# Will this change to a Trainium2 kernel pass its check?

The kernel runs 3 model parts in a row (whispe, codegen350, persimmon) on the 8 cores of one Trainium2 chip. It is written with Tile and Bass and kept as a source tree under src/, which a build step joins into one file. The check builds it, runs it in the instruction-level simulator with the race detector on, and compares the outputs with a reference. The source before the change passes.

## The change

~~~diff
--- a/src/common/quadnorm.py
+++ b/src/common/quadnorm.py
@@ -14,7 +14,7 @@
     S, m = K.sem, K.mem
     K.pe.wait_ge(S.cmb, q + 1)
     K.pe.matmul(chain_bank(K, q)[:, 256:258], lhsT=m.quad[:].rearrange("k j t -> k (j t)"), rhs=m.mv[:, q, :], start=True, stop=True).then_inc(S.cmo, 1)
-def finish(K, q, src, gain=None, bias=None):
+def finish(K, q, src, gain=None, bias=None, tables=None):
     S, m = K.sem, K.mem
     mom = chain_bank(K, q)[:, 256:258]
     cent, out, var, rstd = m.cent[:, q % 2, :], m.hq[:, q % 2, :], m.var[:, q : q + 1], m.rstd[:, q : q + 1]
@@ -25,6 +25,8 @@
     K.pool.wait_ge(S.vr, q + 1)
     K.pool.tensor_tensor(out=rstd, in0=var, in1=m.half[:], op=ALU.pow).then_inc(S.pw, 1)
     if gain is not None:
+        if tables:
+            K.dve.wait_ge(*tables)
         K.dve.scalar_tensor_tensor(out=cent, in0=src, scalar=mom[:, 0:1], in1=gain, op0=ALU.subtract, op1=ALU.mult).then_inc(S.dv, 1)
         K.dve.wait_ge(S.dv, DV0 + 4 * q + 4)
     K.dve.wait_ge(S.pw, q + 1)
--- a/src/whispe/oproj.py
+++ b/src/whispe/oproj.py
@@ -44,7 +44,5 @@
     quadnorm.read(K, b, m.z[:, b, :])
 def finish(K, b):
     m = K.mem
-    if b == 0:
-        K.dve.wait_ge(K.sem.tq4, 2)
-    quadnorm.finish(K, b, m.z[:, b, :], m.tableq[:, 0, :], m.tableq[:, 1, :])
+    quadnorm.finish(K, b, m.z[:, b, :], m.tableq[:, 0, :], m.tableq[:, 1, :], tables=(K.sem.tq4, 2))
 
--- a/src/whispe/order.py
+++ b/src/whispe/order.py
@@ -62,13 +62,14 @@
                 if b == 0:
                     K.pe.wait_ge(K.sem.colv, 2)
                 scores.maxima_row(K, HEADS, b + 1, b + 1, bank=7)
+            if (b, k) == (2, 5):
+                vectors.quad_tables(K)
             if (b, k) == (2, 2):
                 oproj.turn(K, 0)
             if (b, k) == (2, 3):
                 oproj.project(K, 0)
         softmax.values(K, HEADS, b, b, 4)
         if b == 2:
-            vectors.quad_tables(K)
             quadnorm.combine(K, 0)
             oproj.finish(K, 0)
         softmax.values(K, HEADS, b, b, 5)
~~~

## Review

The change moves vectors.quad_tables to an earlier slot and moves the tq4 wait inside quadnorm.finish. Where are quad_tables, tq4 and tableq set and used over the whole of src/?

~~~text
$ grep -rnE 'quad_tables|tq4|tableq|tq\b' src
src/common/arena.py:39:    ("vecq", [128, 256], BF), ("spread", [128, 128], BF), ("tableq", [128, 4, 256], BF),
src/common/vectors.py:29:def quad_tables(K):
src/common/vectors.py:36:        K.act.copy(out=m.tableq[:, a : a + 2, :], in_=m.bank(a, 2).rearrange("p (a c) -> p a c", a=2)[:, :, 0:256]).then_inc(S.tq4, 1)
src/common/quadnorm.py:32:        K.dve.wait_ge(S.tq, q - 1)
src/common/quadnorm.py:43:    t.then_inc(S.tq, 1)
src/common/quadnorm.py:44:    K.act.wait_ge(S.tq, q + 1)
src/common/sems.py:7:    dv cmb cmo vr pw hq tq hs
src/common/sems.py:10:    small col colv tab tp4 tq4
src/whispe/order.py:71:            vectors.quad_tables(K)
src/whispe/order.py:82:    K.pe.wait_ge(K.sem.tq4, 2)
src/whispe/oproj.py:48:        K.dve.wait_ge(K.sem.tq4, 2)
src/whispe/oproj.py:49:    quadnorm.finish(K, b, m.z[:, b, :], m.tableq[:, 0, :], m.tableq[:, 1, :])
src/codegen350/norm.py:7:    quadnorm.finish(K, 3 + b, m.y[:, b, :], m.tableq[:, 2, :], m.tableq[:, 3, :])
~~~

The grep showed quad_tables defined at src/common/vectors.py line 29, called at src/whispe/order.py line 71, with tq4 waits at order.py line 82 and oproj.py line 48. What does the order file place around the old and new slots?

~~~text
$ cat -n src/whispe/order.py | sed -n '1,80p'
1	from src.codegen350 import norm as next_norm
2	from src.codegen350 import tables
3	from src.common import consts, exchange, quadnorm, scores, softmax, vectors
4	from src.persimmon import fuse
5	from src.whispe import ffn, first_scores, norm_in, oproj, out, qkv
6	from src.whispe.config import HEADS
7	def heads(K):
8	    K.act.preload_act_table_set("exp_and_others")
9	    keep_columns = vectors.first_columns(K)
10	    consts.warm(K, 44, 6)
11	    stats(K, 0)
12	    for i in (0, 1):
13	        norm_in.normalize(K, i)
14	        norm_in.turn(K, i)
15	    keep_columns()
16	    consts.warm(K, 12, 6)
17	    stats(K, 1)
18	    norm_in.gain(K, 0)
19	    for i in (2, 3):
20	        norm_in.normalize(K, i)
21	        norm_in.turn(K, i)
22	    stats(K, 2)
23	    qkv.project(K, 0)
24	    norm_in.gain(K, 1)
25	    keep(K, 0)
26	    for i in (4, 5):
27	        norm_in.normalize(K, i)
28	        norm_in.turn(K, i)
29	    qkv.project(K, 1)
30	    norm_in.gain(K, 2)
31	    keep(K, 1)
32	    qkv.project_qk(K, 2)
33	    first_scores.part(K, 0)
34	    qkv.project_v(K, 2)
35	    keep(K, 2)
36	    exchange.hello(K)
37	    K.pe.wait_ge(K.sem.hevv, 4)
38	    first_scores.part(K, 1)
39	    K.pe.wait_ge(K.sem.qe, 9)
40	    consts.warm(K, 12, 0)
41	    scores.maxima_row(K, HEADS, 0, 0)
42	    scores.score_half(K, HEADS, 1, 1, 0)
43	    vectors.later_vectors(K)
44	    K.pe.wait_ge(K.sem.aug, 12)
45	def stats(K, b):
46	    for i in (2 * b, 2 * b + 1):
47	        norm_in.stats(K, i)
48	def keep(K, b):
49	    for x in range(3):
50	        qkv.keep(K, b, x)
51	def rounds(K):
52	    ahead = {(0, 1): (1, 1), (0, 4): (2, 0), (1, 1): (2, 1)}
53	    for b in range(3):
54	        for k in range(6):
55	            softmax.piece(K, HEADS, b, b, k)
56	            if k >= 2:
57	                softmax.values(K, HEADS, b, b, k - 2)
58	            if (b, k) in ahead:
59	                r, T = ahead[b, k]
60	                scores.score_half(K, HEADS, r, r, T)
61	            if (b, k) in ((0, 5), (1, 3)):
62	                if b == 0:
63	                    K.pe.wait_ge(K.sem.colv, 2)
64	                scores.maxima_row(K, HEADS, b + 1, b + 1, bank=7)
65	            if (b, k) == (2, 2):
66	                oproj.turn(K, 0)
67	            if (b, k) == (2, 3):
68	                oproj.project(K, 0)
69	        softmax.values(K, HEADS, b, b, 4)
70	        if b == 2:
71	            vectors.quad_tables(K)
72	            quadnorm.combine(K, 0)
73	            oproj.finish(K, 0)
74	        softmax.values(K, HEADS, b, b, 5)
75	        if b == 0:
76	            exchange.wait_hello(K)
77	        oproj.deal_mix(K, b)
78	def blocks(K):
79	    quadnorm.turn(K, 0, 0)
80	    oproj.turn(K, 1)
~~~

The grep showed that quad_tables copies from m.bank(a, 2) into m.tableq on the act queue. Which banks, inputs and waits does the whole of vectors.py use?

~~~text
$ cat -n src/common/vectors.py | sed -n '1,60p'
1	from src.common.kit import BF, row, rows_of
2	LANDED = 14 * 16
3	def small_loads(K):
4	    m, ins = K.mem, K.ins
5	    quads = ("whispe_g_m", "whispe_b_m", "codegen350_g_a", "codegen350_b_a")
6	    loads = [(m.vecq[rows_of(a)][0:4], ins[n].rearrange("(j c) -> j c", j=4)) for a, n in enumerate(quads)]
7	    at = 0
8	    for n in ("whispe_b_up", "codegen350_b_up", "persimmon_b_up", "persimmon_g_m", "persimmon_b_m"):
9	        src = ins[n].rearrange("(r c) -> r c", c=256)
10	        loads.append((m.vecb[at : at + src.shape[0]], src))
11	        at += src.shape[0]
12	    loads += [(m.bo1[:], row(ins["whispe_b_o"])), (m.bd12[0:1], row(ins["whispe_b_down"])), (m.bd12[32:33], row(ins["codegen350_b_down"]))]
13	    loads += [(t[:], ins["codegen350_" + n].rearrange("(i p) f -> p i f", p=128)) for t, n in ((m.rcos, "cos"), (m.rsin, "sin"))]
14	    for dst, src in loads:
15	        K.sp.dma_start(out=dst, in_=src).then_inc(K.sem.small, 16)
16	def columns(K, raw, n):
17	    out = K.mem.bank(7).bitcast(BF)
18	    for v in range(4):
19	        part = raw[:, v:256:2] if v < 2 else raw[:, 128 * (v - 2) : 128 * (v - 1)]
20	        ins = K.pe.transpose(out[:, 32 * v : 32 * v + n], part, K.mem.ident[0:n, 0:n])
21	    ins.then_inc(K.sem.col, 1)
22	    return out[:, 0:128].rearrange("p (v r) -> p v r", v=4)[:, :, 0:n]
23	def first_columns(K):
24	    src = columns(K, K.mem.veca, 9)
25	    def keep():
26	        K.dve.wait_ge(K.sem.col, 1)
27	        K.dve.tensor_copy(out=K.mem.cola[:], in_=src).then_inc(K.sem.colv, 1)
28	    return keep
29	def quad_tables(K):
30	    S, m = K.sem, K.mem
31	    K.pe.wait_ge(S.mx, 12)
32	    for a in range(4):
33	        K.pe.matmul(m.bank(a)[:, 0:256], lhsT=m.spread[rows_of(a)][0:4], rhs=m.vecq[rows_of(a)][0:4], start=True, stop=True).then_inc(S.tp4, 1)
34	    for a in (0, 2):
35	        K.act.wait_ge(S.tp4, a + 2)
36	        K.act.copy(out=m.tableq[:, a : a + 2, :], in_=m.bank(a, 2).rearrange("p (a c) -> p a c", a=2)[:, :, 0:256]).then_inc(S.tq4, 1)
37	def later_vectors(K):
38	    K.pe.wait_ge(K.sem.small, LANDED)
39	    src = columns(K, K.mem.vecb, 24)
40	    K.dve.wait_ge(K.sem.col, 2)
41	    K.dve.tensor_copy(out=K.mem.colb[:], in_=src).then_inc(K.sem.colv, 1)
~~~

vectors.py lines 29 to 36 showed pe writing banks 0 to 3 after mx reaches 12, and act copying them into tableq; order.py lines 54 to 69 showed the new slot falls before softmax.values(2, 4). Who reads and writes banks 0 to 3, and who increments mx, in softmax.py?

~~~text
$ cat -n src/common/softmax.py | sed -n '1,80p'
1	from src.common.kit import ACT, ALU
2	SCALE = 0.125
3	def piece(K, A, r, b, k):
4	    S, m, n, f = K.sem, K.mem, A.piece0[r] + k, A.first(b, k)
5	    bank = m.bank(4 + n % 2)
6	    if k == 0:
7	        K.pe.wait_ge(S.mq, r + 1)
8	    if n >= 2:
9	        K.pe.wait_ge(S.ex, n - 1)
10	    diagonal = A.causal and 128 * k >= 256 * b
11	    K.pe.matmul(bank[:, 0:256], lhsT=m.ident[:], rhs=m.qn[:, 0:256], start=True, stop=True)
12	    for h in range(2):
13	        at = 256 * h + f
14	        ins = K.pe.matmul(bank[:, at : 256 * h + 256], lhsT=m.ka[:, h, 128 * k : 128 * k + 128], rhs=m.qa[:, h, 256 * b + f : 256 * b + 256], start=True, stop=not diagonal)
15	        if diagonal:
16	            ins = K.pe.matmul(bank[:, at : at + 128], lhsT=m.ident[:], rhs=m.mask_kq[:], start=False, stop=True)
17	    ins.then_inc(S.s2, 1)
18	    K.act.wait_ge(S.s2, n + 1)
19	    if n >= 4:
20	        K.act.wait_ge(S.av, n - 3)
21	    both = bank.rearrange("k (h q) -> k h q", h=2)
22	    K.act.activation(out=m.pT[:, n % 4, :, f:256], in_=both[:, :, f:256], func=ACT.Exp, scale=SCALE).then_inc(S.ex, 1)
23	def values(K, A, r, b, k):
24	    S, m, n = K.sem, K.mem, A.piece0[r] + k
25	    bank = m.bank(A.mix_bank)
26	    K.pe.wait_ge(S.ex, n + 1)
27	    if k == 0 and r:
28	        K.pe.wait_ge(S.mix, r)
29	        if r == 4:
30	            K.pe.wait_ge(S.mg, 4)
31	    for T in range(2):
32	        if A.causal and 128 * k >= 256 * b + 128 * (T + 1):
33	            continue
34	        for h in range(2):
35	            ins = K.pe.matmul(
36	                bank[:, 65 * (2 * T + h) : 65 * (2 * T + h) + 65], lhsT=m.pT[:, n % 4, h, 128 * T : 128 * T + 128], rhs=m.v[:, k, h, :],
37	                start=(k, T, h) == (0, 0, 0), stop=k == A.chunks(b) - 1, skip_group_check=True,
38	            )
39	    ins.then_inc(S.av, 1)
40	def mix(K, A, r, b):
41	    S, m = K.sem, K.mem
42	    rows = m.bank(A.mix_bank)[:, 0:260].rearrange("q (g c) -> q g c", g=4)
43	    K.dve.wait_ge(S.av, A.piece0[r] + A.chunks(b))
44	    K.dve.reciprocal(out=m.rsum[:].unsqueeze(2), in_=rows[:, :, 64:65]).then_inc(S.rs, 1)
45	    K.dve.wait_ge(S.rs, r + 1)
46	    out = m.mix[:, r].rearrange("q T (h c) -> q (T h) c", h=2)
47	    K.dve.tensor_tensor(out=out, in0=rows[:, :, 0:64], in1=m.rsum[:].unsqueeze(2).broadcast_to([128, 4, 64]), op=ALU.mult).then_inc(S.mix, 1)
~~~

vectors.py showed the pe wait on mx 12 standing before the four table matmuls, and order.py showed oproj.turn(K, 0) and oproj.project(K, 0) at k 2 and 3 of round 2. Which banks, semaphores and engines do oproj.turn, project, deal_mix and finish use?

~~~text
$ cat -n src/whispe/oproj.py | sed -n '1,60p'
1	from src.common import quadnorm
2	from src.common.softmax import mix
3	from src.common.exchange import HERE, deal_tokens
4	from src.common.kit import ALU, BF, quarter, rows_of
5	from src.common.stream import landed
6	from src.whispe.config import HEADS, load
7	def deal_mix(K, b):
8	    S, m = K.sem, K.mem
9	    mix(K, HEADS, b, b)
10	    K.pool.wait_ge(S.mix, b + 1)
11	    deal_tokens(K, m.mixg[:, b], m.mix[:, b], S.r_mix[b])
12	def turn(K, b):
13	    S, m = K.sem, K.mem
14	    out = quadnorm.chain_bank(K, b).bitcast(BF)[:, 640:896]
15	    if b == 0:
16	        K.pe.wait_ge(S.mq, 3)
17	    elif b == 1:
18	        K.pe.wait_ge(S.mix, 3)
19	    else:
20	        K.pe.wait_ge(S.hs, 1)
21	    K.pe.wait_ge(S.r_mix[b], HERE)
22	    for s in range(8):
23	        ins = K.pe.transpose(out[:, 32 * s : 32 * s + 32], m.mixg[:, b, s, :], m.ident[0:32, 0:32])
24	    ins.then_inc(S.mt, 1)
25	    K.dve.wait_ge(S.mt, b + 1)
26	    K.dve.tensor_copy(out=m.mixgT[:, b % 2], in_=out.rearrange("p (s t) -> p s t", s=8)).then_inc(S.mg, 1)
27	def project(K, b):
28	    S, m, out = K.sem, K.mem, quadnorm.chain_bank(K, b)[:, 0:256]
29	    if b == 0:
30	        for j in range(4):
31	            K.dve.wait_ge(*landed(K, load(f"xq{j}")))
32	    K.pe.wait_ge(S.mg, b + 1)
33	    for j in range(4):
34	        K.pe.matmul(out[rows_of(j)], lhsT=m.ones[0:1, 0:32], rhs=m.bo1[0:1, quarter(j)], start=True, stop=False)
35	    for s in range(8):
36	        if b == 0 and s % 2 == 0:
37	            K.pe.wait_ge(*landed(K, load(f"wo{s // 2}")))
38	        for j in range(4):
39	            ins = K.pe.matmul(out[rows_of(j)], lhsT=m.mixgT[:, b % 2, s, :], rhs=m.wo1[:, s, quarter(j)], start=False, stop=s == 7)
40	    ins.then_inc(S.zp, 1)
41	    K.dve.wait_ge(S.zp, b + 1)
42	    K.dve.tensor_tensor(out=m.z[:, b, :], in0=out, in1=m.xq[:, b, :], op=ALU.add).then_inc(S.zc, 1)
43	    K.dve.wait_ge(S.zc, b + 1)
44	    quadnorm.read(K, b, m.z[:, b, :])
45	def finish(K, b):
46	    m = K.mem
47	    if b == 0:
48	        K.dve.wait_ge(K.sem.tq4, 2)
49	    quadnorm.finish(K, b, m.z[:, b, :], m.tableq[:, 0, :], m.tableq[:, 1, :])
~~~

order.py line 73 showed oproj.finish(K, 0) after quadnorm.combine, and the change moves the tq4 wait into quadnorm.finish. Which instructions on dve precede the gain branch in quadnorm.finish, and which of them read tableq?

~~~text
$ cat -n src/common/quadnorm.py | sed -n '1,60p'
1	from src.common.exchange import HERE, gather
2	from src.common.kit import ALU, BF, EPS
3	DV0 = 12
4	def chain_bank(K, q):
5	    return K.mem.bank(7 if q in (0, 2) else 6)
6	def read(K, q, src):
7	    S, st, mv = K.sem, K.mem.stat[:, q, :], K.mem.mv[:, q, :]
8	    K.dve.bn_stats(out=st, in_=src).then_inc(S.dv, 1)
9	    K.dve.wait_ge(S.dv, DV0 + 4 * q + 1)
10	    K.dve.bn_aggr(out=mv, in_=st).then_inc(S.dv, 1)
11	    K.dve.wait_ge(S.dv, DV0 + 4 * q + 2)
12	    K.dve.scalar_tensor_tensor(out=mv[:, 1:2], in0=mv[:, 0:1], scalar=mv[:, 0:1], in1=mv[:, 1:2], op0=ALU.mult, op1=ALU.add).then_inc(S.cmb, 1)
13	def combine(K, q):
14	    S, m = K.sem, K.mem
15	    K.pe.wait_ge(S.cmb, q + 1)
16	    K.pe.matmul(chain_bank(K, q)[:, 256:258], lhsT=m.quad[:].rearrange("k j t -> k (j t)"), rhs=m.mv[:, q, :], start=True, stop=True).then_inc(S.cmo, 1)
17	def finish(K, q, src, gain=None, bias=None):
18	    S, m = K.sem, K.mem
19	    mom = chain_bank(K, q)[:, 256:258]
20	    cent, out, var, rstd = m.cent[:, q % 2, :], m.hq[:, q % 2, :], m.var[:, q : q + 1], m.rstd[:, q : q + 1]
21	    K.dve.wait_ge(S.cmo, q + 1)
22	    K.dve.tensor_scalar(out=var, in0=mom[:, 0:1], scalar1=mom[:, 0:1], scalar2=mom[:, 1:2], op0=ALU.mult, op1=ALU.subtract).then_inc(S.dv, 1)
23	    K.dve.wait_ge(S.dv, DV0 + 4 * q + 3)
24	    K.dve.tensor_scalar(out=var, in0=var, scalar1=-1.0, scalar2=EPS, op0=ALU.mult, op1=ALU.add).then_inc(S.vr, 1)
25	    K.pool.wait_ge(S.vr, q + 1)
26	    K.pool.tensor_tensor(out=rstd, in0=var, in1=m.half[:], op=ALU.pow).then_inc(S.pw, 1)
27	    if gain is not None:
28	        K.dve.scalar_tensor_tensor(out=cent, in0=src, scalar=mom[:, 0:1], in1=gain, op0=ALU.subtract, op1=ALU.mult).then_inc(S.dv, 1)
29	        K.dve.wait_ge(S.dv, DV0 + 4 * q + 4)
30	    K.dve.wait_ge(S.pw, q + 1)
31	    if q >= 2:
32	        K.dve.wait_ge(S.tq, q - 1)
33	    if gain is not None:
34	        K.dve.scalar_tensor_tensor(out=out, in0=cent, scalar=rstd, in1=bias, op0=ALU.mult, op1=ALU.add).then_inc(S.hq, 1)
35	    else:
36	        K.dve.tensor_scalar(out=out, in0=src, scalar1=mom[:, 0:1], scalar2=rstd, op0=ALU.subtract, op1=ALU.mult).then_inc(S.hq, 1)
37	def turn(K, q, slot):
38	    S, m = K.sem, K.mem
39	    out = chain_bank(K, q).bitcast(BF)[:, 640:896]
40	    K.pe.wait_ge(S.hq, q + 1)
41	    for u in range(2):
42	        t = K.pe.transpose(out[:, 128 * u : 128 * u + 128], m.hq[:, q % 2, u:256:2], m.ident[:])
43	    t.then_inc(S.tq, 1)
44	    K.act.wait_ge(S.tq, q + 1)
45	    K.act.copy(out=m.hT[:, q, :], in_=out).then_inc(S.hs, 1)
46	    K.pool.wait_ge(S.hs, q + 1)
47	    gather(K, m.every[:, slot], m.hT[:, q, :], S.r_h[q])
48	def gathered(K, slot, c):
49	    j, u = divmod(c, 2)
50	    at = 32 * (4 * u + j)
51	    return K.mem.every[:, slot, :, at : at + 32]
52	def arrived(K, q):
53	    return K.sem.r_h[q], HERE
~~~

order.py lines 55 to 64 showed scores.score_half and scores.maxima_row interleaved with softmax.piece. Which banks do these functions write, and which semaphores guard them?

~~~text
$ cat -n src/common/scores.py | sed -n '1,80p'
1	from src.common.kit import ALU, AX, BF, block, heads
2	def score_half(K, A, r, b, T, banks=None, after=None):
3	    S, m, banks = K.sem, K.mem, banks or A.score_banks
4	    q0 = 256 * b + 128 * T
5	    top = q0 + 128 if A.causal else A.keys
6	    out = [m.bank(banks[h], 2 if A.keys > 512 else 1) for h in range(2)]
7	    K.pe.wait_ge(S.mx, 4 * r + 2 * T if after is None else after)
8	    spans = [(k, min(top, k + 512)) for k in range(0, top, 512)]
9	    for k0, k1 in spans:
10	        for h in range(2):
11	            last = not A.causal and k1 == top
12	            ins = K.pe.matmul(out[h][:, k0:k1], lhsT=m.qn[heads(h), q0 : q0 + 128], rhs=m.kn[heads(h), k0:k1], start=True, stop=not A.causal or k1 < top)
13	            if last:
14	                ins.then_inc(S.sc, 1)
15	    if A.causal:
16	        for h in range(2):
17	            K.pe.matmul(out[h][:, q0:top], lhsT=m.ident[:], rhs=m.mask_qk[:], start=False, stop=True).then_inc(S.sc, 1)
18	    K.dve.wait_ge(S.sc, 4 * r + 2 * T - 2)
19	    width = 1024 if A.keys > 512 else 512
20	    step = (banks[1] - banks[0]) * 512 // width
21	    first = banks[0] * 512 // width
22	    both = m.psum[:].rearrange("q (x k) -> q x k", k=width)[:, first : first + step + 1 : step, 0:top]
23	    K.dve.tensor_reduce(out=m.mcol[:, r % 2, T::2], in_=both, axis=AX.X, op=ALU.max, negate=True).then_inc(S.mx, 2)
24	def maxima_row(K, A, r, b, bank=None):
25	    S, m, n = K.sem, K.mem, A.piece0[r]
26	    out = m.bank(4 + n % 2 if bank is None else bank).bitcast(BF)[64:65, 0:512]
27	    K.pe.wait_ge(S.mx, 4 * r + 4)
28	    if n >= 2 and bank is None:
29	        K.pe.wait_ge(S.ex, n - 1)
30	    for i in range(4):
31	        ins = K.pe.transpose(out[:, 128 * i : 128 * i + 128], m.mcol[:, r % 2, i : i + 1], m.ident[:])
32	    ins.then_inc(S.mr, 1)
33	    K.act.wait_ge(S.mr, r + 1)
34	    K.act.copy(out=m.qa[64:65, :, block(b)], in_=out.rearrange("o (h q) -> o h q", h=2)).then_inc(S.mq, 1)
~~~

softmax.py showed pieces in banks 4 and 5 and values in A.mix_bank, scores.py the mx increments of 2 on dve, quadnorm.py that only the gain step and later touch tableq. Which values do the heads configurations set over the whole of src/?

~~~text
$ grep -rnE 'mix_bank|score_banks|piece0|Heads\(|HEADS =' src
src/common/scores.py:3:    S, m, banks = K.sem, K.mem, banks or A.score_banks
src/common/scores.py:25:    S, m, n = K.sem, K.mem, A.piece0[r]
src/common/softmax.py:4:    S, m, n, f = K.sem, K.mem, A.piece0[r] + k, A.first(b, k)
src/common/softmax.py:24:    S, m, n = K.sem, K.mem, A.piece0[r] + k
src/common/softmax.py:25:    bank = m.bank(A.mix_bank)
src/common/softmax.py:42:    rows = m.bank(A.mix_bank)[:, 0:260].rearrange("q (g c) -> q g c", g=4)
src/common/softmax.py:43:    K.dve.wait_ge(S.av, A.piece0[r] + A.chunks(b))
src/common/heads.py:6:    piece0: dict
src/common/heads.py:7:    score_banks: tuple
src/common/heads.py:8:    mix_bank: int
src/whispe/config.py:4:HEADS = Attention(keys=768, causal=False, piece0={0: 0, 1: 6, 2: 12}, score_banks=(0, 2), mix_bank=6)
src/codegen350/config.py:6:HEADS = Attention(keys=512, causal=True, piece0={3: 18, 4: 22}, score_banks=(2, 3), mix_bank=7)
src/codegen350/ffn.py:21:    out = m.bank(HEADS.mix_bank).bitcast(BF)[:, 640:896]
~~~

config.py gave mix_bank 6 and score_banks 0 and 2. The earlier print of order.py ended at line 80, inside blocks. What stands after line 80, and what does the pe wait on tq4 at line 82 precede?

~~~text
$ cat -n src/whispe/order.py | sed -n '78,130p'
78	def blocks(K):
79	    quadnorm.turn(K, 0, 0)
80	    oproj.turn(K, 1)
81	    oproj.project(K, 1)
82	    K.pe.wait_ge(K.sem.tq4, 2)
83	    consts.warm(K, 14, 0)
84	    quadnorm.combine(K, 1)
85	    oproj.finish(K, 1)
86	    consts.warm(K, 36, 0)
87	    for m in range(4):
88	        ffn.up(K, 0, m)
89	        if m == 1:
90	            quadnorm.turn(K, 1, 1)
91	            oproj.turn(K, 2)
92	        if m == 2:
93	            oproj.project(K, 2)
94	    ffn.down_first(K, 0)
95	    quadnorm.combine(K, 2)
96	    oproj.finish(K, 2)
97	    pieces(K, 0)
98	    deal(K, 0)
99	    for m in range(4):
100	        ffn.up(K, 1, m)
101	        if m == 0:
102	            quadnorm.turn(K, 2, 2)
103	        if m % 2:
104	            fuse.chunk(K, m // 2)
105	    tables.widen(K)
106	    ffn.down_first(K, 1)
107	    out.add(K, 0)
108	    next_norm.read(K, 0)
109	    pieces(K, 1)
110	    deal(K, 1)
111	    quadnorm.combine(K, 3)
112	    next_norm.finish(K, 0)
113	    fuse.columns(K)
114	    for m in range(4):
115	        ffn.up(K, 2, m)
116	        if m == 0:
117	            tables.turn(K)
118	        if m == 1:
119	            quadnorm.turn(K, 3, 0)
120	        if m % 2:
121	            fuse.chunk(K, 2 + m // 2)
122	    ffn.down_first(K, 2)
123	    out.add(K, 1)
124	    next_norm.read(K, 1)
125	    pieces(K, 2)
126	    quadnorm.combine(K, 4)
127	    next_norm.finish(K, 1)
128	    fuse.chunk(K, 4)
129	def pieces(K, b):
130	    for n, T in ffn.PIECES:
~~~

scores.py and softmax.py count mx, ex and av. Where are mx, ex, av, cmo, vr and pw incremented and waited for over the whole of src/?

~~~text
$ grep -rnE 'S\.(mx|ex|av|cmo|vr|pw|tp4|tq4|col|colv)\b|sem\.(mx|ex|av|cmo|vr|pw|tp4|tq4|col|colv)\b' src
src/common/vectors.py:21:    ins.then_inc(K.sem.col, 1)
src/common/vectors.py:26:        K.dve.wait_ge(K.sem.col, 1)
src/common/vectors.py:27:        K.dve.tensor_copy(out=K.mem.cola[:], in_=src).then_inc(K.sem.colv, 1)
src/common/vectors.py:31:    K.pe.wait_ge(S.mx, 12)
src/common/vectors.py:33:        K.pe.matmul(m.bank(a)[:, 0:256], lhsT=m.spread[rows_of(a)][0:4], rhs=m.vecq[rows_of(a)][0:4], start=True, stop=True).then_inc(S.tp4, 1)
src/common/vectors.py:35:        K.act.wait_ge(S.tp4, a + 2)
src/common/vectors.py:36:        K.act.copy(out=m.tableq[:, a : a + 2, :], in_=m.bank(a, 2).rearrange("p (a c) -> p a c", a=2)[:, :, 0:256]).then_inc(S.tq4, 1)
src/common/vectors.py:40:    K.dve.wait_ge(K.sem.col, 2)
src/common/vectors.py:41:    K.dve.tensor_copy(out=K.mem.colb[:], in_=src).then_inc(K.sem.colv, 1)
src/common/quadnorm.py:16:    K.pe.matmul(chain_bank(K, q)[:, 256:258], lhsT=m.quad[:].rearrange("k j t -> k (j t)"), rhs=m.mv[:, q, :], start=True, stop=True).then_inc(S.cmo, 1)
src/common/quadnorm.py:21:    K.dve.wait_ge(S.cmo, q + 1)
src/common/quadnorm.py:24:    K.dve.tensor_scalar(out=var, in0=var, scalar1=-1.0, scalar2=EPS, op0=ALU.mult, op1=ALU.add).then_inc(S.vr, 1)
src/common/quadnorm.py:25:    K.pool.wait_ge(S.vr, q + 1)
src/common/quadnorm.py:26:    K.pool.tensor_tensor(out=rstd, in0=var, in1=m.half[:], op=ALU.pow).then_inc(S.pw, 1)
src/common/quadnorm.py:30:    K.dve.wait_ge(S.pw, q + 1)
src/common/scores.py:7:    K.pe.wait_ge(S.mx, 4 * r + 2 * T if after is None else after)
src/common/scores.py:23:    K.dve.tensor_reduce(out=m.mcol[:, r % 2, T::2], in_=both, axis=AX.X, op=ALU.max, negate=True).then_inc(S.mx, 2)
src/common/scores.py:27:    K.pe.wait_ge(S.mx, 4 * r + 4)
src/common/scores.py:29:        K.pe.wait_ge(S.ex, n - 1)
src/common/softmax.py:9:        K.pe.wait_ge(S.ex, n - 1)
src/common/softmax.py:20:        K.act.wait_ge(S.av, n - 3)
src/common/softmax.py:22:    K.act.activation(out=m.pT[:, n % 4, :, f:256], in_=both[:, :, f:256], func=ACT.Exp, scale=SCALE).then_inc(S.ex, 1)
src/common/softmax.py:26:    K.pe.wait_ge(S.ex, n + 1)
src/common/softmax.py:39:    ins.then_inc(S.av, 1)
src/common/softmax.py:43:    K.dve.wait_ge(S.av, A.piece0[r] + A.chunks(b))
src/whispe/norm_in.py:37:    K.act.wait_ge(S.colv, 1)
src/whispe/order.py:63:                    K.pe.wait_ge(K.sem.colv, 2)
src/whispe/order.py:82:    K.pe.wait_ge(K.sem.tq4, 2)
src/whispe/ffn.py:11:            K.act.wait_ge(K.sem.colv, 2)
src/whispe/first_scores.py:26:        K.dve.tensor_tensor(out=cols, in0=cols, in1=m.mpart[:], op=ALU.min).then_inc(S.mx, 4)
src/whispe/qkv.py:27:        K.pe.wait_ge(S.colv, 1)
src/whispe/oproj.py:48:        K.dve.wait_ge(K.sem.tq4, 2)
src/codegen350/tables.py:28:    ins.then_inc(S.colv, 1)
src/codegen350/ffn.py:46:        K.pe.wait_ge(S.ex, 24)
src/codegen350/qkv.py:36:        K.pool.wait_ge(S.colv, 3)
src/codegen350/qkv.py:37:        K.dve.wait_ge(S.colv, 3)
~~~

The grep showed first_scores.py adding 4 to mx at line 26, and order.py lines 33 and 38 call first_scores.part. Does this sum with scores.py to 12 by the end of the three rounds?

~~~text
$ cat -n src/whispe/first_scores.py | sed -n '1,35p'
1	from src.common.kit import ALU, AX, heads
2	BANKS = ((2, 3), (5, 7))
3	def part(K, part):
4	    S, m = K.sem, K.mem
5	    k0, k1 = ((0, 512), (512, 768))[part]
6	    K.pe.wait_ge(S.qe, (6, 8)[part])
7	    if part == 0:
8	        K.pe.wait_ge(S.hev, 16)
9	    for T in range(2):
10	        if part:
11	            K.pe.wait_ge(S.mp, T + 1)
12	        for h in range(2):
13	            ins = K.pe.matmul(
14	                m.bank(BANKS[T][h])[:, 0 : k1 - k0], lhsT=m.qn[heads(h), 128 * T : 128 * T + 128], rhs=m.kn[heads(h), k0:k1], start=True, stop=True
15	            )
16	        ins.then_inc(S.sc0, 1)
17	    for T in range(2):
18	        K.dve.wait_ge(S.sc0, 2 * part + T + 1)
19	        a, b = BANKS[T]
20	        both = m.psum[:].rearrange("q (x k) -> q x k", k=512)[:, a : b + 1 : b - a, 0 : k1 - k0]
21	        out = m.mcol[:, 0, T::2] if part else m.mpart[:, T]
22	        K.dve.tensor_reduce(out=out, in_=both, axis=AX.X, op=ALU.max, negate=True).then_inc(S.mp, 1)
23	    if part:
24	        K.dve.wait_ge(S.mp, 4)
25	        cols = m.mcol[:, 0, :].rearrange("q (h T) -> q T h", h=2)
26	        K.dve.tensor_tensor(out=cols, in0=cols, in1=m.mpart[:], op=ALU.min).then_inc(S.mx, 4)
~~~

first_scores.py line 26 adds 4 to mx and four score_half turns add 2 each, which makes 12. Each hazard named from the change is closed by lines read, apart from library behaviour not opened. Does the check agree that the changed kernel passes?

## Verdict

1. The change emits quad_tables before values(2,4) instead of after it, and dve waits for tq4 just before the gain step, for each block.
2. Banks 0 to 3: pe waits for mx 12 (vectors.py 31). mx gets 4 (first_scores.py 26) plus four times 2 (scores.py 23), so the last score reads are finished; maxima_row for round 2 already waits for 12. Values use bank 6, pieces banks 4 and 5, chain 0 bank 7. The next writer, warm on bank 0, follows the tq4 wait at order.py 82.
3. act order is unchanged: values emits nothing on act, so exp(2,5) still precedes both copies. values(2,5) needs ex 18, and that exp needs av 14 from values(2,1), ahead on pe. No cycle appears.
4. Input vecq: pe passed small 14*16 (later_vectors).
5. The dve wait: the var steps and the pool pow before it touch mom, var, rstd and half. tableq is first read as gain, after the wait; bias follows on dve. codegen350 reads rows 2 and 3 later on dve, after count 2.
6. tq4 receives exactly two increments, so repeated waits are met at once.
7. The heaviest risk, an early overwrite of banks 0 to 3, is closed by step 2.

Forecast: passes.

## The check

~~~text
tile_stack_whispe_codegen350_persimmon.py: 40 modules, 1455 lines
Relative error of output 0 in the simulator: 3.332e-03
Relative error of output 1 in the simulator: 4.742e-03
Relative error of output 2 in the simulator: 5.692e-03
1 passed
~~~

## What the pass rests on

The check passed with three outputs within 6e-03 of the reference, so the changed kernel holds, but it did not show which order carries it. Does removing the moved tq4 wait in quadnorm.finish leave the dve read of tableq unordered behind the act copies?

The wait of dve for tq4 count 2, which the change moved into quadnorm.finish, puts the first dve reads of tableq rows 0 and 1 behind the act copies at vectors.py line 36. The wait for cmo follows the pe combine, and pe passes it without waiting for those copies; pw and dv come from pool and dve. Without the tq4 wait, the gain read of block 0 and the act write have no order, so the race detector should report a data race on tableq, even if the copies finish earlier in time.

~~~diff
--- a/src/common/quadnorm.py
+++ b/src/common/quadnorm.py
@@ -25,8 +25,6 @@
     K.pool.wait_ge(S.vr, q + 1)
     K.pool.tensor_tensor(out=rstd, in0=var, in1=m.half[:], op=ALU.pow).then_inc(S.pw, 1)
     if gain is not None:
-        if tables:
-            K.dve.wait_ge(*tables)
         K.dve.scalar_tensor_tensor(out=cent, in0=src, scalar=mom[:, 0:1], in1=gain, op0=ALU.subtract, op1=ALU.mult).then_inc(S.dv, 1)
         K.dve.wait_ge(S.dv, DV0 + 4 * q + 4)
     K.dve.wait_ge(S.pw, q + 1)
~~~

Data race: the race detector should raise RaceCondition on tableq between the act copy and the dve scalar_tensor_tensor of block 0. A less likely outcome is an uninitialized read, if dve arrives before the copy.

~~~text
tile_stack_whispe_codegen350_persimmon.py: 40 modules, 1453 lines
E   concourse.bass_interp.WorkerRaceCondition: Worker process crashed during simulation: 1 (exit code 1), 2 (exit code 1), 3 (exit code 1), 4 (exit code 1), 5 (exit code 1), 6 (exit code 1), 7 (exit code 1), 8 (exit code 1)
E   Worker 1 raised bass_rust.RaceCondition: Single-core race (core 0)
E   READ(timed_kernel/tableq_139) without proper synchronization with prior op WRITE(timed_kernel/tableq_139) which is Activation instruction #56, but this READ is only synchronized with Activation instructions through #54.
E   Prior Instruction I-1154 : ACT TensorCopy wait:S[tp4]>=2 out=[dt.bfloat16@timed_kernel/tableq_139_set:[[1024, 128], [1, 512]]] in=[dt.float32@banks_set:[[4096, 128], [512, 2], [1, 256]]]  update:S[tq4]++1 layer=timed_kernel
E   Current Instruction I-1170 : DVE TensorScalarPtr out=[dt.float32@timed_kernel/cent_166_set:[[512, 128], [1, 256]]] in=[dt.float32@timed_kernel/z_161_set:[[768, 128], [1, 256]], dt.float32@banks_set+3840:[[4096, 128], [1, 1]], dt.bfloat16@timed_kernel/tableq_139_set:[[1024, 128], [1, 256]]] op0=AluOpType.subtract reverse0=False op1=AluOpType.mult reverse1=False apply_transpose=False is_tensor_scalar_addr=False is_scalar_tensor_tensor=True is_tensor_tensor_scan=False negate_second_output=False  update:S[dv]++1 layer=timed_kernel
E   Prior WRITE AP: PhysicalAccessPattern(ap=[[1024, 128], [1, 512]], offset=0, dtype=dt.bfloat16, dynamic_ap_info=None, memref='timed_kernel/tableq_139', memsetref='timed_kernel/tableq_139_set', shape_register=None, bass_ap=None)
E   Current READ AP: PhysicalAccessPattern(ap=[[1024, 128], [1, 256]], offset=0, dtype=dt.bfloat16, dynamic_ap_info=None, memref='timed_kernel/tableq_139', memsetref='timed_kernel/tableq_139_set', shape_register=None, bass_ap=None)
E   Shadow view of prior WRITE:668
E   Shadow view of current READ:674
E   Prior Instruction Traceback:
E     File "test_sim_stack_whispe_codegen350_persimmon.py", line 1161, in test_tile_stack_whispe_codegen350_persimmon
E       _rtest()
E     File "test_sim_stack_whispe_codegen350_persimmon.py", line 867, in test_tile_stack_whispe_codegen350_persimmon
E       _ret = tile_stack_whispe_codegen350_persimmon_kernel(tc, ins, outs)
E     File "src/main.py:24, in tile_stack_whispe_codegen350_persimmon_kernel
E       schedule__layers(K)
E     File "src/schedule.py:46, in schedule__layers
E       whispe_order__rounds(K)
E     File "src/whispe/order.py:66, in whispe_order__rounds
E       common_vectors__quad_tables(K)
E     File "src/common/vectors.py:36, in common_vectors__quad_tables
E       K.act.copy(out=m.tableq[:, a : a + 2, :], in_=m.bank(a, 2).rearrange("p (a c) -> p a c", a=2)[:, :, 0:256]).then_inc(S.tq4, 1)
E   Current Instruction Traceback:
E     File "test_sim_stack_whispe_codegen350_persimmon.py", line 1161, in test_tile_stack_whispe_codegen350_persimmon
E       _rtest()
E     File "test_sim_stack_whispe_codegen350_persimmon.py", line 867, in test_tile_stack_whispe_codegen350_persimmon
E       _ret = tile_stack_whispe_codegen350_persimmon_kernel(tc, ins, outs)
E     File "src/main.py:24, in tile_stack_whispe_codegen350_persimmon_kernel
E       schedule__layers(K)
E     File "src/schedule.py:46, in schedule__layers
E       whispe_order__rounds(K)
E     File "src/whispe/order.py:74, in whispe_order__rounds
E       whispe_oproj__finish(K, 0)
E     File "src/whispe/oproj.py:47, in whispe_oproj__finish
E       common_quadnorm__finish(K, b, m.z[:, b, :], m.tableq[:, 0, :], m.tableq[:, 1, :], tables=(K.sem.tq4, 2))
E     File "src/common/quadnorm.py:28, in common_quadnorm__finish
E       K.dve.scalar_tensor_tensor(out=cent, in0=src, scalar=mom[:, 0:1], in1=gain, op0=common_kit__ALU.subtract, op1=common_kit__ALU.mult).then_inc(S.dv, 1)
E   caused by RuntimeError: in instruction I-1170: OpDebugInfo(OpDebugInfoData { op_name: None, tensorizer_id: None, filename: Some("tile_stack_whispe_codegen350_persimmon.py"), lineno: Some(296), bass_funcname: Some("common_quadnorm__finish"), kernel_name: Some("test_tile_stack_whispe_codegen350_persimmon:timed_kernel"), 
E   (The other workers' errors are in this exception's `raised`, and on stderr.)
1 failed
~~~

## Why

The changed kernel passed because dve still waits for tq4 to reach 2 before it reads tableq rows 0 and 1. In src/common/vectors.py line 36, act copies the tables into tableq and increments tq4 twice. In src/common/quadnorm.py, the moved wait stands directly before the scalar_tensor_tensor that reads the gain. With that wait removed, worker 1 raised RaceCondition: the dve read for block 0 was synchronized with act only through instruction 54, while the tableq write was 56. The runs do not isolate the earlier slot of quad_tables, whose matmuls into banks 0 to 3 follow the pe wait for mx 12.

In these versions, block 0's gain read raced without a tq4 wait ahead of it on dve, and the check passed with that wait at the start of oproj.finish or directly before the read.

Read before the verdict: src/whispe/order.py:1-80, src/common/vectors.py:1-60, src/common/softmax.py:1-80, src/whispe/oproj.py:1-60, src/common/quadnorm.py:1-60, src/common/scores.py:1-80, src/whispe/order.py:78-130, src/whispe/first_scores.py:1-35.
